# Will this change to a Trainium2 kernel pass its check?

The kernel runs 3 model parts in a row (qformer, siglip, santa) on the 8 cores of one Trainium2 chip. It is written with Tile and Bass and kept as a source tree under src/, which a build step joins into one file. The check builds it, runs it in the instruction-level simulator with the race detector on, and compares the outputs with a reference. The source before the change passes.

## The change

~~~diff
--- a/src/common/order.py
+++ b/src/common/order.py
@@ -1,7 +1,7 @@
 from contextlib import contextmanager
 ENGINES = ("pe", "act", "dve", "pool")
 RING = 8
-LEAVE = 2400
+LEAVE = 1800
 VECTORS = 3
 class Lines:
     def __init__(self, tc):
--- a/src/qformer/layer.py
+++ b/src/qformer/layer.py
@@ -134,7 +134,7 @@
             columns.append(pack.turn(s, sums[0], "act"))
             for i, bank in enumerate(banks):
                 mlp.bias(s, plan, i, bank)
-            pace(s, 2, 3)
+            pace(s, 3, 3)
             for engine in ("act", "dve"):
                 s.wait(engine, columns[0])
         columns = []
@@ -166,7 +166,7 @@
     consts = kit.consts
     stream.batch("w_o b of siglip", kit.lines.opened + 1)
     with section(kit, "fold") as s:
-        s.gate(delay=LEAVE)
+        s.gate(delay=LEAVE // 3)
         fold.start(s, plan, (5, 6))
         weights.bias(s, next_plan, 2, range(weights.FIRST))
         scaled = weights.scale(s, next_plan)
--- a/src/santa/loads.py
+++ b/src/santa/loads.py
@@ -9,7 +9,9 @@
     k, v = (ins[f"santa_{name}_past"][:, 0, :, :] for name in "kv")
     pairs, rest = v[:, 0:256, :].rearrange("b (p j) e -> p b j e", j=2), v[:, 256:320, :].rearrange("b s e -> s b e")
     yield "v of santa", plan.v, [(plan.v[:, :, 0:2, :], pairs), (plan.v[0:64, :, 2, :], rest)]
-    yield "k of santa", plan.k, [(plan.k[:, :, :, :], k.rearrange("(m i) (p j) e -> (i p) m j e", i=2, j=5))]
+    pairs = k.rearrange("(m i) (p j) e -> (i p) m j e", i=2, j=5)
+    for name, part in (("a", slice(0, 3)), ("b", slice(3, 6))):
+        yield f"k {name} of santa", plan.k, [(plan.k[:, part, :, :], pairs[:, part, :, :])]
     yield by_rows("w_o of santa", plan.w_o, ins["santa_w_o"])
 def late_vectors(kit, pack):
     for name in ("g_a", "b_a"):
--- a/src/schedule.py
+++ b/src/schedule.py
@@ -32,7 +32,8 @@
         three = SantaPlan(kit, two.end)
         loads = [*qformer_source(kit, one), *siglip_source(kit, two), *santa_source(kit, three)]
         vectors = [*qformer_vectors(kit, one), *siglip_vectors(kit, two), *santa_vectors(kit, two.pack)]
-        loads = ahead(loads, "k of santa", "v of santa")
+        for name in ("k a of santa", "k b of santa"):
+            loads = ahead(loads, name, "v of santa")
         stream = Stream(kit, between(loads, vectors, "w_co"))
         wires = Exchange(kit, one.posts())
         start(kit, one, two, three)
--- a/src/siglip/layer.py
+++ b/src/siglip/layer.py
@@ -38,7 +38,7 @@
     wires.push("mix3", sends, 8)
 def feed_forward(kit, plan, wires, stream, all_y0, next_plan):
     rows, sums, banks, spots = (5, 6, 7), (3, 4, 2), (0, 6, 1), (7, 5, 0)
-    stream.batch("k of santa", kit.lines.opened + 1)
+    stream.batch("k a of santa", kit.lines.opened + 1)
     with section(kit, "siglip_feed_forward") as s:
         s.gate(delay=LEAVE)
         preload(s, kit.ACT.Gelu_apprx_tanh)
@@ -47,7 +47,7 @@
         pace(s, 2, 1)
         def fill():
             mlp.bias(s, plan, 0, banks[0])
-            pace(s, 3, 1)
+            pace(s, 4, 1)
         close.first(s, plan, 1)
         projected = close.project(s, plan, rows)
         kept, normed = close.norm(s, plan, rows, (1, 7, 5), projected, fill)
@@ -72,6 +72,9 @@
         s.rest(plan.w_down_a, plan.w_down_b, all_y0, plan.b_o, plan.pack.cols, *plan.stats.tensors)
         s.rest(kit.consts.eye, kit.consts.power, kit.consts.eye4, kit.consts.ones, kit.consts.zeros)
     wires.post("parts3", [scatter(plan.parts[:, :], plan.part[:, :], "R (S r) n -> S (R r) n")])
+    with section(kit, "behind_parts3") as s:
+        gate = s.gate(delay=LEAVE // 3)
+    stream.batch("k b of santa", gate)
 def hand_over(kit, plan, wires, stream, next_plan):
     with section(kit, "siglip_fold") as s:
         s.early("act", plan.y1)
~~~

## Review

The diff changes LEAVE, a gate delay and the order of stream batches; its first hunk lies in src/common/order.py. This read is to find out what gate and early do, and which waits a section's instructions take from them.

~~~text
$ cat -n src/common/order.py | sed -n '1,80p'
1	from contextlib import contextmanager
2	ENGINES = ("pe", "act", "dve", "pool")
3	RING = 8
4	LEAVE = 2400
5	VECTORS = 3
6	class Lines:
7	    def __init__(self, tc):
8	        names = [*ENGINES, *(f"load{k}" for k in range(RING)), *(f"vec{k}" for k in range(VECTORS))]
9	        self.semaphores = {name: tc.alloc_semaphore(name) for name in names}
10	        self.gate, self.opened = tc.alloc_semaphore("gate"), 0
11	def whole(tensor):
12	    return tensor[tuple(slice(None) for _ in tensor.shape)]
13	class Section:
14	    def __init__(self, kit, lines, done):
15	        self.kit, self.lines, self.done = kit, lines, done
16	        self.count, self.reached, self.first, self.fixed = {}, {}, None, {}
17	        self.asked, self.resting = set(), []
18	        self.engines = {"pe": kit.pe, "act": kit.act, "dve": kit.dve, "pool": kit.pool, "sp": kit.sp}
19	    def mark(self, line, ins, by=1):
20	        ins.then_inc(self.lines[line], by)
21	        self.count[line] = self.count.get(line, 0) + by
22	        self.first = self.first or (line, self.count[line])
23	        return line, self.count[line]
24	    def wait(self, engine, *marks):
25	        for mark in marks:
26	            line, n = mark
27	            if self.reached.get((engine, line), 0) < n:
28	                self.engines[engine].wait_ge(self.lines[line], n)
29	                self.reached[engine, line] = n
30	    def op(self, engine, after, call, *args, **kwargs):
31	        self.wait(engine, *after)
32	        return self.mark(engine, call(*args, **kwargs))
33	    def early(self, engine, *tensors, cols=None):
34	        for tensor in tensors:
35	            spot = tensor[(slice(0, 1),) * len(tensor.shape)]
36	            if engine == "act":
37	                zeros, more = self.kit.consts.zeros, {} if cols is None else {"bias": cols[0:1, :]}
38	                func = self.kit.ACT.Copy if cols is None else self.kit.ACT.Identity
39	                mark = self.op("act", (), self.kit.act.activation, spot, zeros[0:1, 0:1], func, **more)
40	                self.keep([mark], zeros)
41	            else:
42	                mark = self.op(engine, (), self.engines[engine].memset, spot, 0.0)
43	        self.wait(engine, mark)
44	    def gate(self, *marks, delay=0):
45	        self.wait("pool", *marks)
46	        lines = self.kit.lines
47	        self.kit.pool.nop(**({"cycle_cnt": delay} if delay else {})).then_inc(lines.gate, 1)
48	        lines.opened += 1
49	        return lines.opened
50	    def keep(self, marks, *tensors):
51	        for t in tensors:
52	            if id(t) in self.kit.fixed:
53	                self.fixed[id(t)] = t
54	        for mark in marks:
55	            self.asked.add(mark)
56	            self.list(mark, tensors)
57	    def list(self, mark, tensors):
58	        line, n = mark
59	        more = [whole(t) for t in tensors if id(t) not in self.fixed]
60	        self.done.setdefault((self.lines[line], n), []).extend(more)
61	    def rest(self, *tensors):
62	        self.keep((), *tensors)
63	        self.resting.extend(tensors)
64	    def close(self):
65	        kit, consts = self.kit, self.kit.consts
66	        ends = [mark for mark in self.count.items() if mark in self.asked]
67	        for line, _ in ends if self.resting else ():
68	            if line == "act":
69	                self.op("act", (), kit.act.activation, consts.spill[0:1, :], consts.zeros[0:1, 0:1], kit.ACT.Copy)
70	                self.rest(consts.spill, consts.zeros)
71	            elif line == "dve":
72	                self.op("dve", (), kit.dve.memset, consts.blank[:, :], 0.0)
73	                self.rest(consts.blank)
74	        for mark in self.count.items():
75	            self.list(mark, self.resting)
76	    def banks(self, marks, *numbers):
77	        self.keep(marks, *(self.kit.arena.banks[k] for k in numbers))
78	@contextmanager
79	def section(kit, name):
80	    done = {}
~~~

Lines 44-49 show that gate issues a pool nop with a delay, increments the gate semaphore outside mark, and returns the new opened count. The diff opens a section behind_parts3 that holds nothing but a gate. What does the section manager at line 79 do with a section that has no mark?

~~~text
$ cat -n src/common/order.py | sed -n '78,140p'
78	@contextmanager
79	def section(kit, name):
80	    done = {}
81	    with kit.tc.tile_critical(name=name, done=done):
82	        s = Section(kit, kit.lines.semaphores, done)
83	        yield s
84	        s.close()
85	        if s.fixed:
86	            line, n = s.first
87	            done.setdefault((s.lines[line], n), []).extend(whole(t) for t in s.fixed.values())
~~~

Lines 44-49 of src/common/order.py also show that the number returned by gate is a plain count, and the diff passes such a number to stream.batch. How does the stream in src/common/stream.py, the likely home of batch, use that number and the batch name to order its loads, and which semaphores does it use?

~~~text
$ cat -n src/common/stream.py | sed -n '1,60p'
1	from src.common.order import RING, section
2	class Stream:
3	    def __init__(self, kit, loads):
4	        self.kit, self.todo, self.turn = kit, list(loads), 0
5	    def batch(self, until, gate=None, flight=RING):
6	        kit, started = self.kit, []
7	        with section(kit, "stream") as s:
8	            if gate is not None:
9	                kit.sp.wait_ge(kit.lines.gate, gate)
10	            name, vectors = None, {}
11	            while name != until:
12	                name, tensor, parts = self.todo.pop(0)
13	                if name.startswith("vec"):
14	                    vectors.setdefault(name, []).extend(t for t, _, _ in parts)
15	                    for _, dst, src in parts:
16	                        s.mark(name, kit.sp.dma_start(dst, src), 16)
17	                    continue
18	                marks = []
19	                for dst, src in parts:
20	                    line = f"load{self.turn % RING}"
21	                    self.turn += 1
22	                    if len(started) >= flight:
23	                        s.wait("sp", started[-flight])
24	                    started.append(s.mark(line, kit.sp.dma_start(dst, src), 16))
25	                    marks.append(started[-1])
26	                s.keep(marks, tensor)
27	            for line, tensors in vectors.items():
28	                s.keep([(line, s.count[line])], *unique(tensors))
29	def unique(tensors):
30	    return {id(tensor): tensor for tensor in tensors}.values()
31	def small(s, line, queue, loads):
32	    for _, dst, src in loads:
33	        mark = s.mark(line, s.engines[queue].dma_start(dst, src), 16)
34	    s.keep([mark], *unique(tensor for tensor, _, _ in loads))
35	def by_rows(name, tensor, src):
36	    return name, tensor, [(tensor[:, :, :], src.rearrange("(k p) n -> p k n", p=128))]
37	def by_threes(name, tensor, src, pieces=slice(None)):
38	    tiles = tensor[:, :, :].rearrange("p (c j) n -> p c j n", j=3)
39	    rows = src.rearrange("(c p j) n -> p c j n", p=128, j=3)
40	    return name, tensor, [(tiles[:, pieces, :, :], rows[:, pieces, :, :])]
41	def by_blocks(name, tensor, src):
42	    return name, tensor, [(tensor[:, :, :], src.rearrange("(p k) n -> p k n", p=128))]
43	def row(tensor, src, at=0):
44	    rows, n = tensor.shape[0], src.shape[0]
45	    src = src.unsqueeze(0)
46	    return tensor, tensor[:, at : at + n], src if rows == 1 else src.to_broadcast([rows, n])
~~~

Lines 5-27 of src/common/stream.py show that batch, when given a gate, waits on sp for the gate count, pops loads until the named one, and marks each part of a load, other than the vec entries, on a load semaphore of a ring of 8. In the diff's hunk of src/schedule.py, what does ahead do to the load order, and in which order do the batches run?

~~~text
$ cat -n src/schedule.py | sed -n '1,78p'
1	from concourse import mybir
2	from concourse.bass import ds
3	from src.common.arena import Arena
4	from src.common.consts import Consts
5	from src.common.exchange import Exchange
6	from src.common.kit import Kit
7	from src.common.matmul import preload
8	from src.common.order import section
9	from src.common.stream import Stream, small
10	from src.qformer import layer as qformer
11	from src.qformer.loads import early_vectors
12	from src.qformer.loads import late_vectors as qformer_vectors
13	from src.qformer.loads import source as qformer_source
14	from src.qformer.plan import Plan as QformerPlan
15	from src.santa import layer as santa
16	from src.santa.loads import late_vectors as santa_vectors
17	from src.santa.loads import rows as santa_rows
18	from src.santa.loads import source as santa_source
19	from src.santa.plan import Plan as SantaPlan
20	from src.santa.plan import constants as santa_constants
21	from src.siglip import layer as siglip
22	from src.siglip.loads import late_vectors as siglip_vectors
23	from src.siglip.loads import rows as siglip_rows
24	from src.siglip.loads import source as siglip_source
25	from src.siglip.plan import Plan as SiglipPlan
26	def run(tc, ins, outs):
27	    with tc.nc.sbuf_tensor("slab", [128, Arena.total()], mybir.dt.uint8), tc.manual_schedule():
28	        kit = Kit(tc, ins, outs, tc.nc.sbuf_base - Arena.total())
29	        kit.consts = Consts(kit)
30	        one = QformerPlan(kit)
31	        two = SiglipPlan(kit, one.end)
32	        three = SantaPlan(kit, two.end)
33	        loads = [*qformer_source(kit, one), *siglip_source(kit, two), *santa_source(kit, three)]
34	        vectors = [*qformer_vectors(kit, one), *siglip_vectors(kit, two), *santa_vectors(kit, two.pack)]
35	        loads = ahead(loads, "k of santa", "v of santa")
36	        stream = Stream(kit, between(loads, vectors, "w_co"))
37	        wires = Exchange(kit, one.posts())
38	        start(kit, one, two, three)
39	        stream.batch("w_ck", flight=5)
40	        qformer.self_attention(kit, one, wires)
41	        qformer.source_rows(kit, one, stream)
42	        qformer.first_close(kit, one, wires, stream)
43	        qformer.cross_start(kit, one, wires)
44	        qformer.cross_attention(kit, one, wires)
45	        plain([*siglip_rows(kit, two), *santa_rows(kit, three)], kit)
46	        qformer.feed_forward(kit, one, wires, stream, two.pack)
47	        qformer.hand_over(kit, one, wires, stream, two)
48	        wires.close()
49	        wires = Exchange(kit, two.posts(one))
50	        qformer.rows_out(kit, one, wires)
51	        siglip.attend(kit, two, wires, one.all_xn0T)
52	        qformer.output(kit, one, wires)
53	        siglip.feed_forward(kit, two, wires, stream, one.all_y0, three)
54	        santa.prepare(kit, three)
55	        wires.close()
56	        wires = Exchange(kit, three.posts(two))
57	        siglip.hand_over(kit, two, wires, stream, three)
58	        santa.columns(kit, three, wires, two.pack, two.all_xn3T)
59	        siglip.rows_out(kit, two, wires)
60	        santa.attend(kit, three, wires, stream)
61	        siglip.output(kit, two, wires)
62	        santa.finish(kit, three, wires, two.x2_cols)
63	        wires.close()
64	        santa.output(kit, three)
65	def ahead(loads, moved, name):
66	    names = [load[0] for load in loads]
67	    loads.insert(names.index(name), loads.pop(names.index(moved)))
68	    return loads
69	def between(loads, vectors, name):
70	    at = [load[0] for load in loads].index(name) + 1
71	    return [*loads[:at], ("vec2", None, vectors), *loads[at:]]
72	def plain(loads, kit):
73	    assert len(loads) == 6
74	    for _, dst, src in loads:
75	        kit.sp.dma_start(dst, src)
76	def start(kit, one, two, three):
77	    with section(kit, "start") as s:
78	        zeros = kit.consts.fill(s)
~~~

The section manager at lines 78-87 of src/common/order.py reads first only if fixed tensors exist, so a gate alone passes there. Stream.batch takes gate counts, and the diff adds one. Where in src/ are batches, gates, gate delays and the counts opened used, and does any of them name a santa load that is renamed?

~~~text
$ grep -rnE '\.batch\(|\.gate\(|\.opened|of santa|LEAVE|lines\.gate|Plan\(|plan\.k\b|\.k\[' src
src/schedule.py:30:        one = QformerPlan(kit)
src/schedule.py:31:        two = SiglipPlan(kit, one.end)
src/schedule.py:32:        three = SantaPlan(kit, two.end)
src/schedule.py:35:        loads = ahead(loads, "k of santa", "v of santa")
src/schedule.py:39:        stream.batch("w_ck", flight=5)
src/common/stream.py:9:                kit.sp.wait_ge(kit.lines.gate, gate)
src/common/order.py:4:LEAVE = 2400
src/common/order.py:10:        self.gate, self.opened = tc.alloc_semaphore("gate"), 0
src/common/order.py:47:        self.kit.pool.nop(**({"cycle_cnt": delay} if delay else {})).then_inc(lines.gate, 1)
src/common/order.py:48:        lines.opened += 1
src/common/order.py:49:        return lines.opened
src/qformer/layer.py:4:from src.common.order import LEAVE, section
src/qformer/layer.py:36:        gate = s.gate(("pe", s.count["pe"]))
src/qformer/layer.py:46:    stream.batch("w_cq", gate)
src/qformer/layer.py:50:    stream.batch("w_up", kit.lines.opened + 1)
src/qformer/layer.py:53:        s.gate(paired)
src/qformer/layer.py:124:    stream.batch("w_o a of siglip", kit.lines.opened + 1)
src/qformer/layer.py:126:        s.gate(delay=LEAVE)
src/qformer/layer.py:167:    stream.batch("w_o b of siglip", kit.lines.opened + 1)
src/qformer/layer.py:169:        s.gate(delay=LEAVE)
src/qformer/layer.py:197:        gate = s.gate(delay=LEAVE)
src/qformer/layer.py:198:    stream.batch("w_o d of siglip", gate)
src/santa/layer.py:33:    stream.batch("w_o of santa", kit.lines.opened + 1)
src/santa/layer.py:35:        s.gate()
src/santa/layer.py:50:        s.rest(plan.received, plan.q, plan.k, plan.k_row, plan.kT, plan.v, plan.p, plan.pT)
src/santa/project.py:14:    return pack.col("g_a of santa", t)
src/santa/project.py:30:    dve, first = s.kit.dve, pack.spot("g_a of santa", 0).start
src/santa/project.py:40:    pairs = [(pack.thin_col("b_a of santa", t), plan.w[:, t, cols]) for t in tiles]
src/santa/attention.py:10:        done = flips(s, [(bank[:, j * 128 : (j + 1) * 128], plan.k[:, m, j, :]) for j in range(5)])
src/santa/loads.py:7:    yield "w_kv of santa", plan.w_kv, [*zip(spots, tiles)]
src/santa/loads.py:8:    yield "w_q of santa", plan.w, [(plan.w[:, :, 0 : c.COLS], ins["santa_w_q"].rearrange("(k p) n -> p k n", p=128))]
src/santa/loads.py:11:    yield "v of santa", plan.v, [(plan.v[:, :, 0:2, :], pairs), (plan.v[0:64, :, 2, :], rest)]
src/santa/loads.py:12:    yield "k of santa", plan.k, [(plan.k[:, :, :, :], k.rearrange("(m i) (p j) e -> (i p) m j e", i=2, j=5))]
src/santa/loads.py:13:    yield by_rows("w_o of santa", plan.w_o, ins["santa_w_o"])
src/santa/loads.py:16:        yield from pack.load_flat(name + " of santa", kit.ins["santa_" + name])
src/siglip/config.py:16:    **dict.fromkeys(("g_a of santa", "b_a of santa"), 16),
src/siglip/layer.py:4:from src.common.order import LEAVE, section
src/siglip/layer.py:30:        s.rest(plan.xT, plan.w_in, plan.w_qkv, plan.pack.cols, plan.q, plan.k, plan.v, plan.p, plan.pT)
src/siglip/layer.py:41:    stream.batch("k of santa", kit.lines.opened + 1)
src/siglip/layer.py:43:        s.gate(delay=LEAVE)
(44 lines in all)
~~~

The diff splits the load of plan.k of santa in two and moves the second half behind parts3. The class SantaPlan in the hunk of src/schedule.py likely lies in src/santa/plan.py. Where in SBUF is k placed, and beside or over which other tensors?

~~~text
$ cat -n src/santa/plan.py | sed -n '1,60p'
1	from src.common.arena import BF16, F32
2	from src.common.softmax import Soft
3	from src.santa import config as c
4	class Plan:
5	    def __init__(self, kit, vec_at):
6	        bf = lambda *shape: (list(shape), BF16)
7	        lay = kit.line_up
8	        for name, tensor in {
9	            **lay("a4", {"t_w": bf(128, c.TILES, c.COLS + 2 * c.THIN)}),
10	            **lay("a1", {"t_w_in": bf(128, c.ONCE_TILES, c.COLS + 2 * c.THIN), "kv_in": bf(128, c.TILES, 2 * c.THIN),
11	                         "t_b_in": bf(1, c.COLS + 2 * c.THIN)}),
12	            **lay("a3", {"t_k": bf(128, 6, 5, 128), "t_v": bf(128, c.BLOCK, 3, 128)}),
13	            **lay("act", {"t_kT": bf(128, c.BLOCK, c.KEYS), "t_w_o": bf(128, c.TILES, c.COLS),
14	                          "w_kv": bf(2 * c.TILES, 128 * c.THIN)}),
15	            **lay("kv", {"t_xT": bf(128, c.ONCE_TILES, c.ROWS), "t_q": bf(128, c.BLOCK, 32), "k_row": bf(c.BLOCK, 128)}),
16	            **lay("row", {"t_p": bf(128, 2, c.KEYS), "t_pT": bf(128, 3, c.BLOCK * c.HEADS)}),
17	            **lay("row", {"far": bf(2, 6, c.KEYS)}, at=7168),
18	            **lay(
19	                "wire",
20	                {
21	                    "t_sent": bf(c.ROWS, c.COLS + 2 * c.THIN),
22	                    "received": bf(c.BLOCK, 8, c.COLS + 2 * c.THIN),
23	                    "t_mix": bf(128, c.HEADS * c.BLOCK),
24	                    "t_all_mix": bf(128, 8, c.HEADS * c.BLOCK),
25	                    "t_y2": bf(c.ROWS, c.COLS),
26	                },
27	                at=22080,
28	            ),
29	            **lay("out", {"t_all_y2": bf(c.ROWS, 8, c.COLS)}),
30	        }.items():
31	            setattr(self, name.removeprefix("t_"), tensor)
32	        rows = {"t_b": bf(1, c.COLS + 2 * c.THIN), "t_b_o": bf(1, c.COLS)}
33	        rows |= {"own": bf(2, 32), "own32": ([2, 32], F32)}
34	        self.b, self.b_o, self.own, self.own32 = lay("vec", rows, vec_at).values()
35	        self.soft = Soft(kit, "sa", "vec", vec_at + 2048, 128, 2)
36	    def posts(self, before):
37	        return {
38	            "xn3": [before.all_xn3T[:, :, :]],
39	            "cols3": [before.x2_cols[:, :]],
40	            "y1": [before.all_y1[:, :, :, :]],
41	            "qkv": [self.received[:, :, :]],
42	            "mix": [self.all_mix[:, :, :]],
43	            "y2": [self.all_y2[:, :, :]],
44	        }
45	def constants(s, plan):
46	    pool = s.kit.pool
47	    own = plan.own32[:, :].rearrange("p (j g) -> p j g", j=2)
48	    blank = s.op("pool", (), pool.memset, own, 0.0)
49	    select = {"out": own, "in_": own, "compare_op": s.kit.ALU.not_equal, "fill": 1.0, "base": 0}
50	    made = s.op("pool", [blank], pool.affine_select, **select, pattern=[[-1, 2], [0, 16]], channel_multiplier=1)
51	    done = s.op("pool", [made], pool.tensor_copy, plan.own[:, :], plan.own32[:, :])
52	    s.keep([done], plan.own, plan.own32)
53	def distances(s, plan):
54	    pool, new = s.kit.pool, plan.far[:, :, c.PAST :]
55	    s.op("pool", (), pool.memset, plan.far[:, :, : c.PAST], 0.0)
56	    blank = s.op("pool", (), pool.memset, new, c.FAR)
57	    select = {"out": new, "in_": new, "compare_op": s.kit.ALU.not_equal, "fill": 0.0, "base": 0}
58	    select |= {"pattern": [[2, 6], [-1, c.BLOCK]], "channel_multiplier": 1}
59	    s.keep([s.op("pool", [blank], pool.affine_select, **select)], plan.far)
~~~

The hunks of src/siglip/layer.py rename one batch, change a pace and add a section and a batch after the post of parts3. Which sections, gates and batches stand around them, and which tiles are still in use on either side?

~~~text
$ cat -n src/siglip/layer.py | sed -n '30,109p'
30	        s.rest(plan.xT, plan.w_in, plan.w_qkv, plan.pack.cols, plan.q, plan.k, plan.v, plan.p, plan.pT)
31	        s.rest(plan.b_heads, *plan.b_mix, *plan.soft.tensors)
32	        s.rest(kit.consts.eye)
33	    def sends(rank):
34	        thin = plan.all_b[rank * c.THIN : (rank + 1) * c.THIN, :]
35	        for t in range(2):
36	            yield half_mates(t), plan.all_a[:, rank, :], plan.mix_a[:, t, :]
37	            yield half_mates(t), thin, plan.mix_b[:, t, :]
38	    wires.push("mix3", sends, 8)
39	def feed_forward(kit, plan, wires, stream, all_y0, next_plan):
40	    rows, sums, banks, spots = (5, 6, 7), (3, 4, 2), (0, 6, 1), (7, 5, 0)
41	    stream.batch("k of santa", kit.lines.opened + 1)
42	    with section(kit, "siglip_feed_forward") as s:
43	        s.gate(delay=LEAVE)
44	        preload(s, kit.ACT.Gelu_apprx_tanh)
45	        close.residual(s, plan, rows, all_y0[:, 0, :])
46	        touch(s, 1, plan.w_thin[:, 0:384])
47	        pace(s, 2, 1)
48	        def fill():
49	            mlp.bias(s, plan, 0, banks[0])
50	            pace(s, 3, 1)
51	        close.first(s, plan, 1)
52	        projected = close.project(s, plan, rows)
53	        kept, normed = close.norm(s, plan, rows, (1, 7, 5), projected, fill)
54	        distances(s, next_plan)
55	        mlp.bias(s, plan, 1, banks[1])
56	        hid = [mlp.up(s, plan, 0, banks[0], each=normed), mlp.up(s, plan, 1, banks[1])]
57	        mlp.residual(s, plan, sums, kept)
58	        mlp.bias(s, plan, 2, banks[2])
59	        turned = [mlp.turn(s, plan, 0, spots[0], hid[0])]
60	        hid.append(mlp.up(s, plan, 2, banks[2]))
61	        turned.append(mlp.turn(s, plan, 1, spots[1], hid[1]))
62	        for m in range(c.HIDDEN_TILES):
63	            if m == 4:
64	                turned.append(mlp.turn(s, plan, 2, spots[2], hid[2]))
65	            summed = mlp.down(s, plan, m, sums, turned[m // 4])
66	        out = mlp.finish(s, plan, sums, summed)
67	        s.keep(out, plan.part)
68	        for mark, bank in zip(out, sums):
69	            s.banks([mark], bank)
70	        s.banks([*hid, *turned], *banks, *spots)
71	        s.rest(plan.x1, plan.xn, plan.hmT, plan.hid, plan.hid_rows, plan.b_up, plan.all_a, plan.all_b, plan.w_o, plan.w_o_late, plan.w_thin, plan.w_up)
72	        s.rest(plan.w_down_a, plan.w_down_b, all_y0, plan.b_o, plan.pack.cols, *plan.stats.tensors)
73	        s.rest(kit.consts.eye, kit.consts.power, kit.consts.eye4, kit.consts.ones, kit.consts.zeros)
74	    wires.post("parts3", [scatter(plan.parts[:, :], plan.part[:, :], "R (S r) n -> S (R r) n")])
75	def hand_over(kit, plan, wires, stream, next_plan):
76	    with section(kit, "siglip_fold") as s:
77	        s.early("act", plan.y1)
78	        s.early("dve", plan.stats.tensors[0], plan.wide, plan.xn3T)
79	        fold.start(s, plan, (3, 4, 2))
80	        turned = project.turn_kv(s, next_plan, 0)
81	        project.bias(s, next_plan, plan.pack, 7, project.Q, range(project.FIRST))
82	        scaled = project.scale(s, next_plan, plan.pack)
83	        joined = project.join(s, next_plan, 0, turned)
84	        summed, seen, rows = fold.rows(s, plan, (3, 4, 2))
85	        s.keep(summed[2:], plan.parts)
86	        biased = project.bias(s, next_plan, plan.pack, 7, project.Q, range(project.FIRST, after.TILES))
87	        done = fold.hand_over(s, plan, 5, after.EPS, seen, rows)
88	        s.keep([done], plan.xn3T)
89	        s.keep([*rows, done], plan.y1)
90	        s.keep([*scaled, joined], next_plan.w_in, next_plan.w)
91	        s.banks(rows, 3, 2, 4)
92	        s.banks([joined], 0)
93	        s.banks([done], 5)
94	        s.banks([biased], 7)
95	        s.rest(plan.b_down, plan.wide, next_plan.w_kv, *plan.stats.tensors[:4], plan.pack.cols, plan.pack.thin, next_plan.b)
96	        s.rest(kit.consts.fold, kit.consts.eye, kit.consts.power, kit.consts.ones)
97	    wires.post("xn3", [gather(plan.all_xn3T[:, :, :], plan.xn3T[:, :], "R p n -> S p R n")])
98	    wires.push("cols3", lambda rank: fold.columns(plan, rank), 8)
99	    with section(kit, "behind_cols3") as s:
100	        gate = s.gate()
101	    stream.batch("v of santa", gate)
102	def rows_out(kit, plan, wires):
103	    halves = slice(0, 16), slice(16, 32)
104	    wires.to_first("y1", lambda rank: [(plan.all_y1[t, rank, :, :], plan.y1[halves[t], :]) for t in range(2)])
105	def output(kit, plan, wires):
106	    wires.store_on_first(kit.outs[1][:, :], plan.all_y1[:, :, :, :].rearrange("t R r n -> (t R r) n"))
~~~

Lines 97-101 of src/siglip/layer.py show an older section with one gate followed by a batch, the form that the diff copies, and line 12 of src/santa/plan.py places k in a3. Where are pace, post, push and close of the exchange defined, and who else uses a3?

~~~text
$ grep -rnE 'def pace|def touch|pace\(|def (post|push|close|to_first|line_up)|pool\.|\bsp\.|lay\("a3"|"a3"|clear' src
src/schedule.py:75:        kit.sp.dma_start(dst, src)
src/schedule.py:85:        two.pack.clear(s)
src/schedule.py:86:        blank = s.op("pool", [built], kit.pool.memset, three.all_y2[:, :, :], 0.0)
src/common/norm.py:29:    root = s.op("pool", [seen], kit.pool.tensor_tensor, stats.rs, stats.ve, kit.consts.power[:rows, :], ALU.pow)
src/common/arena.py:10:    "a3": 18432,
src/common/arena.py:40:    def line_up(self, zone, items, at=0):
src/common/stream.py:9:                kit.sp.wait_ge(kit.lines.gate, gate)
src/common/stream.py:16:                        s.mark(name, kit.sp.dma_start(dst, src), 16)
src/common/stream.py:24:                    started.append(s.mark(line, kit.sp.dma_start(dst, src), 16))
src/common/order.py:47:        self.kit.pool.nop(**({"cycle_cnt": delay} if delay else {})).then_inc(lines.gate, 1)
src/common/order.py:64:    def close(self):
src/common/consts.py:37:        zero = s.op("pool", (), pool.memset, eye32, 0.0)
src/common/consts.py:39:            "pool", [zero], pool.affine_select,
src/common/vectors.py:33:    def clear(self, s):
src/common/vectors.py:34:        s.keep([s.op("pool", (), self.kit.pool.memset, self.rows[:, :], 0.0)], self.rows)
src/common/matmul.py:48:def touch(s, bank, weights):
src/common/matmul.py:52:def pace(s, rounds, bank):
src/common/exchange.py:14:    def post(self, name, sends):
src/common/exchange.py:20:    def push(self, name, sends, senders):
src/common/exchange.py:43:    def to_first(self, name, sends):
src/common/exchange.py:55:                self.kit.sp.dma_start(dst, src)
src/common/exchange.py:62:    def close(self):
src/qformer/layer.py:131:        pace(s, 2, 3)
src/qformer/layer.py:137:            pace(s, 2, 3)
src/qformer/layer.py:179:        pace(s, 3, 1)
src/qformer/layer.py:181:        pace(s, 4, 1)
src/qformer/plan.py:45:        self.w_up, self.w_down = lay("a3", {"w_up": bf(128, c.TILES, c.HIDDEN), "w_down": bf(128, c.TILES, c.DIM)}).values()
src/qformer/plan.py:85:    def posts(self):
src/santa/layer.py:7:        s.keep([s.op("pool", (), kit.pool.memset, plan.q[:, :, :], 0.0)], plan.q)
src/santa/layer.py:58:        pace(s, 4, 2)
src/santa/layer.py:65:    kit.sp.dma_start(kit.outs[2][:, :].rearrange("p (R n) -> p R n", R=8), plan.all_y2[:, :, :])
src/santa/plan.py:12:            **lay("a3", {"t_k": bf(128, 6, 5, 128), "t_v": bf(128, c.BLOCK, 3, 128)}),
src/santa/plan.py:36:    def posts(self, before):
src/santa/plan.py:48:    blank = s.op("pool", (), pool.memset, own, 0.0)
src/santa/plan.py:50:    made = s.op("pool", [blank], pool.affine_select, **select, pattern=[[-1, 2], [0, 16]], channel_multiplier=1)
src/santa/plan.py:51:    done = s.op("pool", [made], pool.tensor_copy, plan.own[:, :], plan.own32[:, :])
src/santa/plan.py:55:    s.op("pool", (), pool.memset, plan.far[:, :, : c.PAST], 0.0)
src/santa/plan.py:56:    blank = s.op("pool", (), pool.memset, new, c.FAR)
src/santa/plan.py:59:    s.keep([s.op("pool", [blank], pool.affine_select, **select)], plan.far)
src/siglip/layer.py:15:        pace(s, 4, 0)
(44 lines in all)
~~~

The grep showed pace(s, rounds, bank) at src/common/matmul.py:52, so both pace edits raise rounds and keep the bank, and it showed lay("a3") in qformer/plan.py:45 and santa/plan.py:12. In src/common/exchange.py, which engines and semaphores do post, push and close use, and can the new gate on pool and its wait on sp block them?

~~~text
$ cat -n src/common/exchange.py | sed -n '1,75p'
1	from concourse import bass, mybir
2	from concourse.libnrt import PhysicalAddress, get_dma_mask_from_physical, logical_to_physical_core_id
3	from src.common.mesh import CORES
4	GROUP = [list(range(CORES))]
5	NODE = 128
6	DIE, ALL_ENGINES = 4, 0xFFFF
7	class Exchange:
8	    def __init__(self, kit, posts):
9	        self.kit, self.posts = kit, posts
10	        shared = [ap for aps in posts.values() for ap in aps]
11	        self.context = kit.tc.collective(replica_groups=GROUP, shared_outs=shared, sems=len(posts))
12	        self.cc = self.context.__enter__()
13	        self.slots = dict(zip(posts, self.cc.sems, strict=True))
14	    def post(self, name, sends):
15	        total = 0
16	        for kind, dst, src, pattern, sizes in sends:
17	            form = {kind: pattern, "sizes": sizes}
18	            total += self.cc.remote_dma_broadcast_einops(dst, src, remote_sem=self.slots[name], **form)
19	        self.cc.wait_inc(self.slots[name], total, acquire=list(self.posts[name]))
20	    def push(self, name, sends, senders):
21	        slot = self.slots[name]
22	        for arm in self.kit.tc.SwitchCoreId([mybir.EngineType.Pool], n=NODE):
23	            rank, transfers = arm.logical % CORES, []
24	            far = self.route(arm.logical, arm.logical ^ DIE)["dma_engine_mask"]
25	            for mask, other in ((ALL_ENGINES & ~far, 0), (far, DIE)):
26	                pieces = []
27	                for ranks, dst, src in sends(rank):
28	                    there = [self.route(arm.logical, arm.logical - rank + r) for r in ranks if (r ^ rank) & DIE == other]
29	                    to = [bass.Dst(dst, rid=way["routing_id"], pnc=way["pid"], write_sem=slot.sem) for way in there]
30	                    pieces += [([src], to)] if to else []
31	                transfers.append(bass.RemoteDMATransfer(dma_engine_mask=mask, pieces=pieces))
32	            self.cc.remote_dma_fused(transfers)
33	        self.cc.wait_inc(slot, senders * bin(far).count("1"), acquire=list(self.posts[name]))
34	    def share(self, name, everywhere, mine):
35	        self.push(name, lambda rank: [(range(CORES), everywhere[:, rank, :], mine)], CORES)
36	    def swap(self, name, sends):
37	        for arm in self.kit.tc.SwitchCoreId([mybir.EngineType.Pool], n=NODE):
38	            route = self.route(arm.logical, arm.logical ^ 1)
39	            for dst, src in sends:
40	                self.cc.remote_dma(dst, src, remote_sem=self.slots[name], **route)
41	            total = len(sends) * engines(route)
42	        self.cc.wait_inc(self.slots[name], total, acquire=list(self.posts[name]))
43	    def to_first(self, name, sends):
44	        slot = self.slots[name]
45	        for arm in self.kit.tc.SwitchCoreId([mybir.EngineType.Pool], n=NODE):
46	            rank = arm.logical % CORES
47	            for dst, src in sends(rank):
48	                self.cc.remote_dma(dst, src, remote_sem=slot, **self.route(arm.logical, arm.logical - rank))
49	            if rank == 0:
50	                total = sum(len(sends(r)) * engines(self.route(r, 0)) for r in range(CORES))
51	                self.cc.wait_inc(slot, total, acquire=list(self.posts[name]))
52	    def store_on_first(self, dst, src):
53	        for arm in self.kit.tc.SwitchCoreId([mybir.EngineType.SP], n=NODE):
54	            if arm.logical % CORES == 0:
55	                self.kit.sp.dma_start(dst, src)
56	    @staticmethod
57	    def route(here, there):
58	        source, target = logical_to_physical_core_id(here), logical_to_physical_core_id(there)
59	        address = PhysicalAddress.from_phys(target)
60	        mask = get_dma_mask_from_physical(source, target)
61	        return {"pid": address.pnc, "routing_id": address.rid, "dma_engine_mask": mask}
62	    def close(self):
63	        self.context.__exit__(None, None, None)
64	def engines(route):
65	    return bin(route["dma_engine_mask"]).count("1")
66	def gather(dst, src, pattern, **sizes):
67	    return "repeat", dst, src, pattern, sizes
68	def scatter(dst, src, pattern, **sizes):
69	    return "rearrange", dst, src, pattern, sizes
~~~

Lines 14-33 and 62-63 of src/common/exchange.py show post and push as calls on the collective, push under a switch on Pool, and close as an exit. The issuing engine of post is not shown by them. Ring lines load0 to load7 are counted anew in each section, so how does tile_critical in lib treat semaphores, done counts and overlapping sections that share a line?

~~~text
$ grep -rnE 'tile_critical|critical.*(semaphore|sem_|done)|done:.*(semaphore|dict)|(semaphore|done).*critical' lib/concourse
(library or docs, not printed)
~~~

The grep named lib/concourse/tile_rust.pyi:849 as the definition of tile_critical with its done argument; a docstring likely follows it. Semantics at entry and exit decide the ring lines. What does it promise about counts of done semaphores from one section to the next and entry waits per engine?

~~~text
$ cat -n lib/concourse/tile_rust.pyi | sed -n '849,926p'
(library or docs, not printed)
~~~

Lines 849-855 of lib/concourse/tile_rust.pyi gave a signature and no promise on counts or entry waits, so that question stays open. Lines 19-25 of src/common/stream.py wait for the DMA flight turns back inside one batch, eight unless flight is given (5 at src/schedule.py:39). How many parts do the loads ahead of k b have, so which load shares its line?

~~~text
$ grep -rnE '^ +(yield|return) .*(by_|plan\.|ins\[)|spots.* = |tiles.* = |^TILES|w_kv|for name, .*slice' src
src/common/norm.py:41:    tiles, done = n // 128, normalize(s, "dve", stats, normed, part, [root])
src/common/stream.py:38:    tiles = tensor[:, :, :].rearrange("p (c j) n -> p c j n", j=3)
src/qformer/selfattn.py:11:        tiles = s.kit.bf16(bank)[:, : 3 * 256]
src/qformer/selfattn.py:12:        spots = tiles.rearrange("p (k i n) -> p k i n", k=3, i=2)
src/qformer/selfattn.py:20:    return xq, copy(s, "dve", plan.x[:, :], plan.xs[:, ds(half, 1), :].squeeze(1))
src/qformer/selfattn.py:62:        tiles = kit.bf16(banks[h])[:, 0:256]
src/qformer/selfattn.py:69:    tiles = [[plan.pT[:, 2 * h + t, :] for t in range(2)] for h in range(3)]
src/qformer/selfattn.py:71:    return marks, turned, finish_mix(s, MIX, marks, plan.cols_self[:, 4:6], plan.mix1)
src/qformer/cross.py:12:    return a, add_col(s, "dve", plan.cq_b[:, :], out[LOW, 128:256], plan.cols_a[LOW, 15:16], scale=c.SCALE)
src/qformer/cross.py:16:        return plan.cq_a[at, :], plan.ck_a[at, :, :]
src/qformer/cross.py:17:    return plan.cq_b[:, :], plan.ck_b[:, :, :]
src/qformer/cross.py:27:    return expo(s, plan.soft, col, plan.cp[h][:, :], wide, [top])
src/qformer/cross.py:31:    return share(s, "dve", plan.soft, col, plan.cp[h][:, :], [done])
src/qformer/cross.py:35:        spots, cut = s.kit.bf16(bank), lambda t: slice(t * 128, (t + 1) * 128)
src/qformer/cross.py:40:    return mix_head(s, banks, plan.cv, [plan.cpT[h][:, t, :] for t in range(8)], h, ())
src/qformer/config.py:2:TILES = DIM // 128
src/qformer/layer.py:34:        tiles = (0, 2, "act"), (1, 3, "dve"), (2, 4, "act"), (3, 0, "dve")
src/qformer/layer.py:123:    consts, rows, sums, banks, spots = kit.consts, (0, 1), (4, 7), (5, 6), (0, 1)
src/qformer/layer.py:202:        return [*((half_mates(t), plan.all_y0[at, 0, :], halves[t]) for t in range(2)), ([0], plan.all_y0[at, 1, :], halves[1])]
src/qformer/source.py:6:    spots = s.kit.bf16(bank).rearrange("p (k n) -> p k n", k=8)
src/qformer/source.py:8:    return copy(s, engine, plan.memT[:, 0:8, m * 128 : (m + 1) * 128], spots, [flipped])
src/qformer/source.py:10:    spots = s.kit.bf16(bank)[:, : 6 * 128].rearrange("p (k n) -> p k n", k=3)
src/qformer/source.py:13:    return copy(s, engine, plan.memT[:, 8:11, m * 128 : (m + 2) * 128], spots, [flipped])
src/qformer/source.py:15:    return chain(s, s.kit.f32(bank), [(plan.w_ck[:, t, 0:128], plan.memT[:, t, :]) for t in range(K)])
src/qformer/source.py:17:    return add_col(s, "act", plan.ck_a[:, 0, :], s.kit.f32(bank), plan.cols_a[:, 12:13], [done])
src/qformer/source.py:19:    return copy(s, engine, plan.w_2[:, :, 64 * half : 64 * half + 64], weights[:, :, 128:192])
src/qformer/source.py:26:    return k_out, copy(s, "act", plan.v_2[HIGH, :], out[HIGH, :])
src/qformer/source.py:28:    spots = s.kit.bf16(bank)[:, 0:256].rearrange("p (m n) -> p m n", m=4)
src/qformer/source.py:30:    return copy(s, "act", plan.cv[:, 0:4, 128:192], spots, [flipped])
src/qformer/source.py:33:    return chain(s, out, [(plan.memT[:, t, at], plan.w_cv[:, t, 0:128]) for t in range(K)])
src/qformer/source.py:35:    spots = s.kit.f32(bank)[:, 0:256].rearrange("p (i n) -> p i n", i=2)
src/qformer/source.py:36:    return copy(s, engine, plan.cv[:, m : m + 2, 0:128], spots, [done])
src/qformer/source.py:39:        return [(plan.cv[:, 4:8, :], plan.cv[:, 0:4, :])]
src/qformer/mlp.py:15:    return s.op("act", [done], s.kit.act.activation, plan.hid_rows[:, cols], out, ACT.Gelu_apprx_tanh)
src/qformer/mlp.py:17:    spots = s.kit.bf16(bank)[:, :CUT]
src/qformer/mlp.py:25:    return [chain(s, out, [(plan.hid[:, m, :], w)], [hid], start=False, stop=last) for out, w in pairs]
src/qformer/mlp.py:27:    return rows.evacuate(s, ("dve", "act"), banks, plan.part, summed)
src/qformer/close.py:49:        spots = [bank[:, t * 128 : (t + 1) * 128] for t in range(3)]
src/qformer/fold.py:27:    return turn_once(s, stats, root, plan.wide[:, :], plan.y0[:, :], bank, plan.xn0T, columns)
src/qformer/loads.py:10:    yield "x", plan.xs, [(plan.xs[:, :, :], ins["qformer_x"].rearrange("(i p) n -> p i n", p=128))]
(103 lines in all)
~~~

The grep did not show the part counts in santa/loads.py or siglip/loads.py, so the question of which load shares the ring line of k b stays open. The pace banks and the gate order are closed by printed lines. Does the check of the changed kernel show a semaphore race on that ring line, or does it pass?

## Verdict

1. LEAVE and the LEAVE // 3 delays only alter cycle_cnt of a Pool nop (order.py:44-49). The batches wait on sp for the gate count, which stays cumulative; delays alone carry no data order.
2. pace takes rounds, then bank (matmul.py:52). Both edits raise rounds and keep banks 3 and 1.
3. The two ahead calls give k a, k b, v. The batches end at k a, k b and v (schedule.py:65-68, stream.py:11-12), so no batch pops past its name.
4. Gate: behind_parts3 is a section with no mark, like behind_cols3 (siglip/layer.py:99-101). close and s.fixed handle it (order.py:64-87). Its increment comes before the batch that waits, and the later opened + 1 in santa/layer.py:33 follows the same counter. No cycle was seen; the issuing engine of post was not read.
5. Memory: k and v are laid out together in a3 (santa/plan.py:12). The earlier a3 tenants are w_up and w_down of qformer (qformer/plan.py:45). k b comes later than k did, and its slice 3:6 is disjoint from 0:3.
6. The weightiest risk is open: k b takes the next line of a ring of 8, and the flight wait (stream.py:22-23) does not span batches. The load seven turns before k a shares that line. It is likely a siglip weight read before parts3, or ordered by Tile. The kernel likely passes.

Forecast: passes.

## The check

~~~text
tile_stack_qformer_siglip_santa.py: 41 modules, 2084 lines
Relative error of output 0 in the simulator: 4.844e-03
Relative error of output 1 in the simulator: 6.056e-03
Relative error of output 2 in the simulator: 6.831e-03
1 passed
~~~

## What the pass rests on

The check passed, and its three relative errors do not show what orders the ring line that k b shares. Which parts does each load of santa have in src/santa/loads.py, so that the load seven turns before k a can be named?

~~~text
$ cat -n src/santa/loads.py | sed -n '1,20p'
1	from src.common.stream import by_rows, row
2	from src.santa import config as c
3	def source(kit, plan):
4	    ins = kit.ins
5	    tiles = [ins["santa_" + name].rearrange("(k p) n -> k (p n)", p=128) for name in ("w_k", "w_v")]
6	    spots = [plan.w_kv[i * c.TILES : (i + 1) * c.TILES, :] for i in range(2)]
7	    yield "w_kv of santa", plan.w_kv, [*zip(spots, tiles)]
8	    yield "w_q of santa", plan.w, [(plan.w[:, :, 0 : c.COLS], ins["santa_w_q"].rearrange("(k p) n -> p k n", p=128))]
9	    k, v = (ins[f"santa_{name}_past"][:, 0, :, :] for name in "kv")
10	    pairs, rest = v[:, 0:256, :].rearrange("b (p j) e -> p b j e", j=2), v[:, 256:320, :].rearrange("b s e -> s b e")
11	    yield "v of santa", plan.v, [(plan.v[:, :, 0:2, :], pairs), (plan.v[0:64, :, 2, :], rest)]
12	    pairs = k.rearrange("(m i) (p j) e -> (i p) m j e", i=2, j=5)
13	    for name, part in (("a", slice(0, 3)), ("b", slice(3, 6))):
14	        yield f"k {name} of santa", plan.k, [(plan.k[:, part, :, :], pairs[:, part, :, :])]
15	    yield by_rows("w_o of santa", plan.w_o, ins["santa_w_o"])
16	def late_vectors(kit, pack):
17	    for name in ("g_a", "b_a"):
18	        yield from pack.load_flat(name + " of santa", kit.ins["santa_" + name])
19	def rows(kit, plan):
20	    yield row(plan.b_o, kit.ins["santa_b_o"])
~~~

The ring line of k b is shared with the load eight turns before it, and that may be a load of siglip. Which parts does the source in src/siglip/loads.py give, and in which order do they end?

~~~text
$ cat -n src/siglip/loads.py | sed -n '1,45p'
1	from src.common.stream import by_threes, row
2	from src.siglip import config as c
3	def source(kit, plan):
4	    ins = kit.ins
5	    for i, name in enumerate(("w_q", "w_k", "w_v")):
6	        _, _, moves = by_threes(name, plan.w_qkv[:, i, :, :], ins["siglip_" + name])
7	        yield f"{name} of siglip", plan.w_qkv, moves
8	    for name, first, end in (("a", 0, 3), ("b", 3, c.EARLY_O)):
9	        yield f"w_o {name} of siglip", plan.w_o, mix_rows(plan.w_o[:, first:end, :], ins["siglip_w_o"], first, end)
10	    yield by_threes("w_up a of siglip", plan.w_up, ins["siglip_w_up"], slice(0, c.EARLY_UP))
11	    yield "w_o c of siglip", plan.w_o_late, mix_rows(plan.w_o_late[:, :, :], ins["siglip_w_o"], c.EARLY_O, 8)
12	    yield "w_o d of siglip", plan.w_thin, thin_rows(kit, plan)
13	    yield by_threes("w_up b of siglip", plan.w_up, ins["siglip_w_up"], slice(c.EARLY_UP, 3))
14	    full, n = (c.HIDDEN_TILES - 1) * 128, c.EARLY_DOWN
15	    tiles = ins["siglip_w_down"][:full, :].rearrange("(k p) n -> p k n", p=128)
16	    last = (plan.w_down_b[: c.HIDDEN - full, c.HIDDEN_TILES - 1 - n, :], ins["siglip_w_down"][full:, :])
17	    yield "w_down a of siglip", plan.w_down_a, [(plan.w_down_a[:, :, :], tiles[:, :n, :])]
18	    yield "w_down b of siglip", plan.w_down_b, [(plan.w_down_b[:, : c.HIDDEN_TILES - 1 - n, :], tiles[:, n:, :]), last]
19	def mix_rows(dst, src, first, end):
20	    rows = src.rearrange("(r j) n -> j r n", j=c.COLS)
21	    return [(dst, rows[0:128, first:end, :])]
22	def thin_rows(kit, plan):
23	    rows = kit.ins["siglip_w_o"].rearrange("(r j) n -> j r n", j=c.COLS)
24	    return [(plan.w_thin[r * c.THIN : (r + 1) * c.THIN, :], rows[128:, r, :]) for r in range(8)]
25	def late_vectors(kit, plan):
26	    ins, pack = kit.ins, plan.pack
27	    for i, name in enumerate(("b_q", "b_k", "b_v")):
28	        yield row(plan.b_qkv, ins["siglip_" + name], at=i * c.COLS)
29	    for name in c.WIDE:
30	        yield pack.load_wide(name, ins["siglip_" + name])
31	    yield row(plan.b_up, ins["siglip_b_up"])
32	def rows(kit, plan):
33	    for name in ("b_o", "b_down"):
34	        yield row(getattr(plan, name), kit.ins["siglip_" + name])
~~~

The half loads of k are read at plan.k[:, m, j, :] in src/santa/attention.py:10, as a printed grep line showed. Do those flips carry any wait of their own for the loads?

~~~text
$ cat -n src/santa/attention.py | sed -n '1,40p'
1	from src.common.matmul import chain, copy, flips, warm
2	from src.common.softmax import expo, inverse, peak, share
3	from src.santa import config as c
4	LAST = slice(0, c.KEYS - 256)
5	NEW = slice(64, 64 + c.BLOCK)
6	def turn_keys(s, plan, pairs, banks):
7	    turned = []
8	    for m, number in zip(pairs, banks):
9	        bank = s.kit.bf16(number)[:, : 5 * 128]
10	        done = flips(s, [(bank[:, j * 128 : (j + 1) * 128], plan.k[:, m, j, :]) for j in range(5)])
11	        turned.append((m, bank.rearrange("p (j i n) -> p i n j", j=5, i=2), done))
12	    return turned
13	def keep_keys(s, plan, turned, engine):
14	    marks = []
15	    for m, bank, done in turned:
16	        for i in range(2):
17	            out = plan.kT[:, 2 * m + i, : c.PAST].rearrange("p (n j) -> p n j", j=5)
18	            mark = copy(s, engine, out, bank[:, i, :, :], [done])
19	        marks.append(mark)
20	    return marks
21	def spread(s, plan):
22	    kit, thin = s.kit, c.THIN
23	    part = lambda at: plan.received[:, :, c.COLS + at : c.COLS + at + thin]
24	    row = copy(s, "act", plan.k_row[:, :].rearrange("p (R n) -> p R n", R=8), part(0))
25	    values = part(thin).unsqueeze(1).to_broadcast([c.BLOCK, c.BLOCK, 8, thin])
26	    v_out = copy(s, "act", plan.v[NEW, :, 2, :].rearrange("p b (R n) -> p b R n", R=8), values)
27	    heads = kit.bf16(3)[:, : c.HEADS * c.BLOCK]
28	    own = [plan.received[:, g // 2, g % 2 * 128 : g % 2 * 128 + 128] for g in range(c.HEADS)]
29	    flipped = flips(s, [(heads[:, g * c.BLOCK : (g + 1) * c.BLOCK], query) for g, query in enumerate(own)])
30	    turned = kit.bf16(4)[:, : c.BLOCK]
31	    key = flips(s, [(turned, plan.k_row[:, :])], [row])
32	    by_pair = heads.rearrange("p (g m i) -> p i m g", g=c.HEADS, i=2)
33	    for i in range(2):
34	        q_out = copy(s, "dve", plan.q[:, i::2, 16 * i : 16 * i + 16], by_pair[:, i, :, :], [flipped], scale=c.SCALE)
35	    k_out = copy(s, "dve", plan.kT[:, :, c.PAST :], turned.unsqueeze(1).to_broadcast([128, c.BLOCK, c.BLOCK]), [key])
36	    return q_out, k_out, v_out
37	def regions(kit):
38	    return [kit.f32((5, 6)[m // 4])[m % 4 * 32 : m % 4 * 32 + 32, : c.KEYS] for m in range(6)]
39	def start_scores(s, plan):
40	    for m, out in enumerate(regions(s.kit)):
~~~

Lines 13-19 of src/siglip/loads.py and 7-14 of src/santa/loads.py give the eight parts 1 w_up b, 1 w_down a, 2 w_down b, 2 w_kv, 1 w_q and 1 k a, so k b takes the line of w_up b. Lines 8-10 of attention.py pass flips no wait. What do the docs say of done?

~~~text
$ grep -rnE 'done=|`done`|in done|done entry' docs
(library or docs, not printed)
~~~

The grep pointed to lines 140-165 of docs/trainium-docs/programming-models/02-tile.md: values count from section entry, and memory under several keys waits for all. What does that text say of a shared semaphore between sections?

~~~text
$ cat -n docs/trainium-docs/programming-models/02-tile.md | sed -n '135,170p'
(library or docs, not printed)
~~~

Lines 153 and 157 of docs/trainium-docs/programming-models/02-tile.md answer: later code that depends on a section's use of a listed tile is given a wait for the listed value, and an increment of a listed semaphore is held until the count of the previous section is reached. The ring line is thus covered. Does the check object once plan.k in k b is listed under another mark than that of its DMA?

The second half of plan.k now arrives in its own section. The flips of turn_keys in src/santa/attention.py:10 name no wait, so Tile must make their reader wait for the load mark that s.keep(marks, tensor) lists at src/common/stream.py:26. The patch keeps that mark in done without a tensor and lists plan.k of k b under a Pool nop that follows nothing of the DMA. Of the marks of that section, only the nop's then stands for plan.k, and the read of plan.k[:, 3:6] is no longer ordered after the DMA write.

~~~diff
--- a/src/common/stream.py
+++ b/src/common/stream.py
@@ -23,7 +23,11 @@
                         s.wait("sp", started[-flight])
                     started.append(s.mark(line, kit.sp.dma_start(dst, src), 16))
                     marks.append(started[-1])
-                s.keep(marks, tensor)
+                if name == "k b of santa":
+                    s.keep(marks)
+                    s.keep([s.mark("pool", kit.pool.nop())], tensor)
+                else:
+                    s.keep(marks, tensor)
             for line, tensors in vectors.items():
                 s.keep([(line, s.count[line])], *unique(tensors))
 def unique(tensors):
~~~

Data race: the build should succeed, and the race detector should report a RaceCondition between the DMA write of k b on a load semaphore and the flips that read plan.k of santa.

~~~text
tile_stack_qformer_siglip_santa.py: 41 modules, 2088 lines
E   concourse.bass_interp.WorkerRaceCondition: Worker process crashed during simulation: 1 (exit code 1), 2 (exit code 1), 3 (exit code 1), 4 (exit code 1), 5 (exit code 1), 6 (exit code 1), 7 (exit code 1), 8 (exit code 1)
E   Worker 1 raised bass_rust.RaceCondition: Single-core race (core 0)
E   READ(timed_kernel/t_k_242) without proper synchronization with prior op WRITE(timed_kernel/t_k_242) that updates load5 to 96, but this READ only waited on load5 >= 80. The prior op is SDMA packets on HWDGE queue of SP (qSPDynamicHW) engines 0,1,2,3,4,5,6,7,8,9,10,11,12,13,14,15 (#69 on engine 0).
E   Prior Instruction I-2691 :  SP DMACopy wait:S[load4]>=96 out=[dt.bfloat16@timed_kernel/t_k_242_set+1920:[[3840, 128], [640, 3], [1, 640]]] in=[dt.bfloat16@santa_k_past_set+245760:[[640, 128], [81920, 3], [1, 640]]] queue=qSPDynamicHW mode=Copy oob_is_err=True cce_op=AluOpType.bypass single_packet=False ant_dge_precooked=True  update:S[load5]+=16 layer=timed_kernel
E   Current Instruction I-3334 :  PE Matmult wait:S[dve]>=184 out=[dt.bfloat16@bank2_set:[[1024, 128], [1, 128]]] in=[dt.bfloat16@timed_kernel/eye_96_set:[[128, 128], [1, 128]], dt.bfloat16@timed_kernel/t_k_242_set+1920:[[3840, 128], [1, 128]]] start_tensor_calc=True stop_tensor_calc=True is_transpose=True tile_size=(128, 128) tile_position=(0, 0)  layer=timed_kernel
E   Prior WRITE AP: PhysicalAccessPattern(ap=[[3840, 128], [640, 3], [1, 640]], offset=1920, dtype=dt.bfloat16, dynamic_ap_info=None, memref='timed_kernel/t_k_242', memsetref='timed_kernel/t_k_242_set', shape_register=None, bass_ap=None)
E   Current READ AP: PhysicalAccessPattern(ap=[[3840, 128], [1, 128]], offset=1920, dtype=dt.bfloat16, dynamic_ap_info=None, memref='timed_kernel/t_k_242', memsetref='timed_kernel/t_k_242_set', shape_register=None, bass_ap=None)
E   Shadow view of prior WRITE:1394
E   Shadow view of current READ:1608
E   Prior Instruction Traceback:
E     File "test_sim_stack_qformer_siglip_santa.py", line 1161, in test_tile_stack_qformer_siglip_santa
E       _rtest()
E     File "test_sim_stack_qformer_siglip_santa.py", line 867, in test_tile_stack_qformer_siglip_santa
E       _ret = tile_stack_qformer_siglip_santa_kernel(tc, ins, outs)
E     File "src/main.py:6, in tile_stack_qformer_siglip_santa_kernel
E       schedule__run(tc, ins, outs)
E     File "src/schedule.py:54, in schedule__run
E       siglip_layer__feed_forward(kit, two, wires, stream, one.all_y0, three)
E     File "src/siglip/layer.py:77, in siglip_layer__feed_forward
E       stream.batch("k b of santa", gate)
E     File "src/common/stream.py:24, in batch
E       started.append(s.mark(line, kit.sp.dma_start(dst, src), 16))
E   Current Instruction Traceback:
E     File "test_sim_stack_qformer_siglip_santa.py", line 1161, in test_tile_stack_qformer_siglip_santa
E       _rtest()
E     File "test_sim_stack_qformer_siglip_santa.py", line 867, in test_tile_stack_qformer_siglip_santa
E       _ret = tile_stack_qformer_siglip_santa_kernel(tc, ins, outs)
E     File "src/main.py:6, in tile_stack_qformer_siglip_santa_kernel
E       schedule__run(tc, ins, outs)
E     File "src/schedule.py:61, in schedule__run
E       santa_layer__attend(kit, three, wires, stream)
E     File "src/santa/layer.py:38, in santa_layer__attend
E       turned = santa_attention__turn_keys(s, plan, range(6), (0, 1, 7, 2, 3, 4))
E     File "src/santa/attention.py:10, in santa_attention__turn_keys
E       done = common_matmul__flips(s, [(bank[:, j * 128 : (j + 1) * 128], plan.k[:, m, j, :]) for j in range(5)])
E     File "src/common/matmul.py:16, in common_matmul__flips
E       ins = s.kit.pe.transpose(out, in_, s.kit.consts.eye[rows, rows])
E   caused by RuntimeError: in instruction I-3334: OpDebugInfo(OpDebugInfoData { op_name: None, tensorizer_id: None, filename: Some("tile_stack_qformer_siglip_santa.py"), lineno: Some(329), bass_funcname: Some("common_matmul__flips"), kernel_name: Some("test_tile_stack_qformer_siglip_santa:timed_kernel"), 
E   (The other workers' errors are in this exception's `raised`, and on stderr.)
1 failed
~~~

## Why

In the changed kernel, Stream.batch in src/common/stream.py lists plan.k of santa under the load mark of k b through s.keep(marks, tensor). The flips at src/santa/attention.py:10 are passed no marks to wait for. With plan.k of k b listed under the mark of a Pool nop instead, the run failed with RaceCondition: a PE read of t_k had waited only on load5 >= 80, while the DMA write raised load5 to 96. With the listing intact the changed kernel passed. These runs do not isolate the new gate, the shorter delays, the extra pace rounds or the ring line that k b shares with w_up b.

In these runs, santa's k loads passed with plan.k listed under their own DMA marks, and the read raced when k b's listing named a Pool nop's mark.

Read before the verdict: src/common/order.py:1-80, src/common/order.py:78-140, src/common/stream.py:1-60, src/schedule.py:1-78, src/santa/plan.py:1-60, src/siglip/layer.py:30-109, src/common/exchange.py:1-75, lib/concourse/tile_rust.pyi:849-926.
